# Will this change to a Trainium2 kernel pass its check?

The kernel runs 3 model parts in a row (pythia1b, helium, granmoe) on the 8 cores of one Trainium2 chip. It is written with Tile and Bass and kept as a source tree under src/, which a build step joins into one file. The check builds it, runs it in the instruction-level simulator with the race detector on, and compares the outputs with a reference. The source before the change passes.

## The change

~~~diff
--- a/src/schedule.py
+++ b/src/schedule.py
@@ -76,7 +76,6 @@
     rotation.emit(k)
     with Section(k) as s:
         down.grid(k, s, LATE, EVEN)
-    k.x.probe(p.probe[:], p.part[LATE][0][:, 0, 0:32], (1, 2, 3, 4, 5, 6, 7))
     k.x.scatter_parts(p.recv[LATE][0][:], p.part[LATE][0][:])
     with Section(k) as s:
         down.tiles(k, s, LATE, ODD)
@@ -120,6 +119,7 @@
         made = gate.products(k, s, gains, between)
         gate.finish(k, s, made, totals[2])
         nc.scalar.preload_act_table(ACT.Sqrt)
+    k.x.probe(p.probe[:], k.he.w_down[3][:, 0, 0:32], (1, 2, 3, 4, 5, 6, 7))
     rows.send(k, p.late_rows, p.rows[LATE])
     with Section(k) as s:
         down.early(k, s, 0, range(6, 8))
~~~

## Review

The change moves the probe call in src/schedule.py from before scatter_parts to a later point before rows.send, and it now reads k.he.w_down[3] in place of p.part[LATE][0]. What does the schedule around both positions contain, and which names are in scope at each?

~~~text
$ cat -n src/schedule.py | sed -n '1,80p'
1	from src.common import rows, setup, warm
2	from src.common.exchange import Exchange
3	from src.common.kernel import Kernel
4	from src.common.names import ACT, ENG
5	from src.common.order import Section, wait
6	from src.granmoe import keys, load as granmoe_load, mix as granmoe_mix, norm as granmoe_norm, output, project as granmoe_project
7	from src.granmoe import rotation, scores as granmoe_scores
8	from src.granmoe.plan import Plan as GranmoePlan
9	from src.helium import down as helium_down, fold as helium_fold, gate, load as helium_load, norm as helium_norm
10	from src.helium.plan import Plan as HeliumPlan
11	from src.pythia1b import down, fold, load, mix, norm, project, scores, tables, up
12	from src.pythia1b.config import EARLY, LATE
13	from src.pythia1b.plan import Plan as PythiaPlan
14	EVEN, ODD = range(0, 16, 2), range(1, 16, 2)
15	def run(tc, ins, outs):
16	    k = Kernel(tc, ins, outs)
17	    setup.place(k)
18	    k.py, k.he, k.gr = PythiaPlan(k), HeliumPlan(k), GranmoePlan(k)
19	    targets = [*k.py.recv[LATE], *k.py.recv[EARLY], *k.py.y, k.gr.y1, *k.he.recv, k.he.recv24, k.gr.recv, k.py.rows[EARLY], k.py.probe]
20	    with tc.manual_schedule():
21	        setup.early(k)
22	        first_loads(k)
23	        k.x = Exchange(k, [t[:] for t in targets] + [t[:, :, :, :] for t in (k.py.late_rows, k.he.all_rows)] + [k.py.all_first_rows[:, :, :]], 40)
24	        first_rows(k)
25	        attention_and_late_rows(k)
26	        late_exchange(k)
27	        granmoe(k, helium(k))
28	        ends(k)
29	        k.x.close()
30	    k.arena.close()
31	def first_loads(k):
32	    with Section(k) as s:
33	        load.rows(k, s)
34	        k.nc.scalar.preload_act_table(ACT.Sqrt)
35	        k.stream.batch(s, k.small[5], load.angles(k) + granmoe_load.angles(k), k.nc.scalar)
36	        k.stream.batch(s, k.small[0], k.vectors[0].loads(), k.nc.sync)
37	        k.stream.batch(s, k.small[1], k.vectors[1].loads(), k.nc.sync)
38	        wait(k.nc.gpsimd, k.mark["x", 2])
39	        s.frees(k.pool.up(k.nc.gpsimd.memset(k.py.seen[:], 0.0)), k.py.seen)
40	def first_rows(k):
41	    load.own_columns(k)
42	    with Section(k) as s:
43	        for name, marks in zip(("w_k", "w_q", "w_v"), (k.stream.run(s, w) for w in load.projections(k))):
44	            for i, mark in enumerate(marks):
45	                k.mark[name, i] = mark
46	        k.stream.run(s, load.weights(k))
47	        vectors, more = norm.emit(k, s)
48	        project.emit(k, s, vectors, more)
49	def attention_and_late_rows(k):
50	    p = k.py
51	    with Section(k) as s:
52	        k.stream.run(s, helium_load.gate_up(k, 0, range(4)))
53	        more = helium_load.gate_up(k, 0, range(4, 8), 1)
54	        k.stream.run(s, more[:4], 4)
55	        k.stream.run(s, more[4:], 2)
56	        rest = scores.emit(k, s)
57	        k.nc.scalar.preload_act_table(ACT.Gelu_apprx_tanh)
58	        late = up.Late(k, s)
59	        late.steps(2)
60	        project.turn_values(k, s)
61	        for one in rest:
62	            scores.divide(k, s, *one)
63	        late.steps(2)
64	        mix.turn(k, s, LATE)
65	        late.steps(2)
66	        mix.values(k, s, LATE)
67	        late.steps(1)
68	        mix.turn(k, s, EARLY)
69	        late.steps(1)
70	        mix.values(k, s, EARLY)
71	        late.finish()
72	        s.frees(k.mark["scores"], p.q, p.k)
73	    with Section(k) as s:
74	        tables.residual(k, s)
75	        rotation.spread(k, s)
76	    rotation.emit(k)
77	    with Section(k) as s:
78	        down.grid(k, s, LATE, EVEN)
79	    k.x.probe(p.probe[:], p.part[LATE][0][:, 0, 0:32], (1, 2, 3, 4, 5, 6, 7))
80	    k.x.scatter_parts(p.recv[LATE][0][:], p.part[LATE][0][:])
~~~

The change moves the probe call within src/schedule.py. Which sections, sends and waits stand before and after the new position, and what comes after the probe that could need it earlier?

~~~text
$ cat -n src/schedule.py | sed -n '81,160p'
81	    with Section(k) as s:
82	        down.tiles(k, s, LATE, ODD)
83	    k.x.scatter_parts(p.recv[LATE][1][:], p.part[LATE][1][:])
84	def late_exchange(k):
85	    p = k.py
86	    with Section(k) as s:
87	        first = up.product(k, s, EARLY, 0)
88	        fold.late(k, s, 0)
89	        up.finish(k, s, EARLY, 0, *first)
90	        up.tiles(k, s, EARLY, (1, 2, 3))
91	        fold.late(k, s, 1)
92	    for j in range(2):
93	        k.x.gather_tiles(p.y[j][:], p.own[LATE][j][:])
94	def helium(k):
95	    nc, p = k.nc, k.py
96	    with Section(k) as s:
97	        more = [(k, s, EARLY, f, *up.product(k, s, EARLY, f)) for f in range(4, 8)]
98	        done, gains = more[-1][-1], []
99	        for which, rest in ((range(0, 2), more[:3]), (range(2, 4), more[3:]), (range(4, 8), [])):
100	            gains += helium_norm.gains(k, s, 0, which)
101	            for one in rest:
102	                up.finish(*one)
103	        odd_weights(k, s, gains[0], done)
104	        nc.scalar.preload_act_table(ACT.Sqrt)
105	        wait(nc.scalar, done)
106	        totals = [helium_norm.squares(k, s, 0)]
107	        keys.pad(k, s)
108	        k.stream.run(s, granmoe_load.cache(k, "k", 6) + granmoe_load.projections(k) + granmoe_load.cache(k, "v", 6))
109	        def odd_rows():
110	            gains.extend(helium_norm.gains(k, s, 1))
111	            totals.append(helium_norm.squares(k, s, 1, totals[0]))
112	        between = {4: lambda _: early_tile(k, s, 0),
113	                   5: lambda _: early_tile(k, s, 1),
114	                   6: lambda _: early_tile(k, s, 2),
115	                   7: lambda _: (odd_rows(), early_tile(k, s, 3)),
116	                   9: lambda _: totals.append(helium_norm.root(k, s, totals[1])),
117	                   10: lambda _: rows.turn(k, s, p.own[LATE], (0, 1), p.rows[LATE], p.rows[LATE][:, :, 0]),
118	                   11: lambda mark: (output.zeros(k, s, mark), early_tile(k, s, 4)),
119	                   12: lambda _: early_tile(k, s, 5)}
120	        made = gate.products(k, s, gains, between)
121	        gate.finish(k, s, made, totals[2])
122	        nc.scalar.preload_act_table(ACT.Sqrt)
123	    rows.send(k, p.late_rows, p.rows[LATE])
124	    with Section(k) as s:
125	        down.early(k, s, 0, range(6, 8))
126	    k.x.scatter_parts(p.recv[EARLY][0][:], p.part[EARLY][0][:])
127	    with Section(k) as s:
128	        down.early(k, s, 1, range(4))
129	        helium_down.grid(k, s)
130	    k.x.scatter_parts(k.he.recv24[:], k.he.part24[:])
131	    with Section(k) as s:
132	        helium_down.tiles(k, s, (8, 10), (nc.scalar,))
133	        turned = keys.pairs(k, s, range(6))
134	        fold.early_on_dve(k, s, 0)
135	        helium_down.tiles(k, s, (12, 14), (nc.scalar,))
136	        turned += keys.pairs(k, s, range(6, 12))
137	        helium_down.tiles(k, s, (9,))
138	        helium_fold.last_rows(k, s)
139	    k.x.send(k.gr.y1[:], k.he.own24[:], repeat="R p t -> S p R t")
140	    k.x.scatter_parts(k.he.recv[0][:], k.he.part[0][:])
141	    with Section(k) as s:
142	        helium_down.tiles(k, s, range(11, 16, 2))
143	    k.x.scatter_parts(k.he.recv[1][:], k.he.part[1][:])
144	    return turned
145	def early_tile(k, s, j):
146	    wait(k.nc.tensor, k.mark["hid", EARLY, 7])
147	    down.early(k, s, 0, (j,))
148	def odd_weights(k, s, here, up_done):
149	    wait(k.nc.sync, here)
150	    marks = k.stream.run(s, helium_load.gate_up(k, 1))
151	    for half in range(2):
152	        k.mark["weights", 8 + 4 * half] = marks[2 * half:2 * half + 2]
153	    wait(k.nc.sync, up_done)
154	    k.stream.run(s, helium_load.down(k) + granmoe_load.output(k))
155	def granmoe(k, turned):
156	    p, he, out = k.py, k.he, k.outs
157	    scalar = k.nc.scalar
158	    granmoe_project.seen(k)
159	    with Section(k) as s:
160	        rows.turn_half(k, s, p.own[EARLY][0], p.first_rows, scalar)
~~~

The diff names probe, w_down and late_rows without showing where they are defined. Where in src/ are probe and its tile defined and used, and which lines name w_down?

~~~text
$ grep -rnE 'probe|w_down' src
src/main.py:9:        "pythia1b_w_up": cols, "pythia1b_b_up": (SPLIT,), "pythia1b_w_down": rows,
src/main.py:10:        "helium_w_gate": cols, "helium_w_up": cols, "helium_w_down": rows,
src/schedule.py:19:    targets = [*k.py.recv[LATE], *k.py.recv[EARLY], *k.py.y, k.gr.y1, *k.he.recv, k.he.recv24, k.gr.recv, k.py.rows[EARLY], k.py.probe]
src/schedule.py:79:    k.x.probe(p.probe[:], p.part[LATE][0][:, 0, 0:32], (1, 2, 3, 4, 5, 6, 7))
src/common/exchange.py:36:    def probe(self, dst, src, order):
src/pythia1b/down.py:10:    return pairs + [(p.w_down[f // 2][:, f % 2, cols], p.hid[half][f][:, rows]) for f in range(FF_TILES)]
src/pythia1b/down.py:13:    s.frees(done, p.w_o, *p.w_down, p.mix[half], *p.hid[half])
src/pythia1b/plan.py:15:        self.w_down = [a("mlp", 8192 * (5 + i), f"w_down{i}", [P, 2, 2048], BF, (0, 10)) for i in range(4)]
src/pythia1b/plan.py:51:        self.probe = a("small", 896, "probe", [P, 8, 32], BF, (0, 11))
src/pythia1b/load.py:31:    return loads + [(t, t[:], tiles(w("w_down")[256 * i:256 * i + 256, :])) for i, t in enumerate(p.w_down)]
src/helium/down.py:8:    return [(p.w_down[f // 2][0:n, f % 2, d * P:(d + 1) * P], p.hid[f][0:n]) for f, n in enumerate(FF)]
src/helium/down.py:24:    s.frees(done, *p.w_down, *p.hid)
src/helium/down.py:40:    s.frees(done, *p.w_down, *p.hid)
src/helium/plan.py:8:        self.w_down = [a("mlp", 8192 * (1 + i), f"h_w_down{i}", [P, 2, 2048], BF, (8, 9)) for i in range(3)]
src/helium/plan.py:9:        self.w_down.append(a("mlp", 32768, "h_w_down3", [P, 1, 2048], BF, (8, 9)))
src/helium/load.py:8:    p, w = k.he, k.ins["helium_w_down"]
src/helium/load.py:9:    loads = [(p.w_down[i], p.w_down[i][:], tiles(w[256 * i:256 * i + 256, :])) for i in range(3)]
src/helium/load.py:10:    return loads + [(p.w_down[3], p.w_down[3][0:112, 0, :], w[768:880, :])]
~~~

The new probe follows gate.finish and stands ahead of rows.send. Line 10 of src/helium/load.py loads partitions 0:112 of h_w_down3, while the diff reads [:, 0, 0:32]. Open hazards: a read of unwritten partitions, a read before the load, the old tile's bytes, and probe counts in the exchange. What does src/common/exchange.py do with the source and the order?

~~~text
$ cat -n src/common/exchange.py | sed -n '1,80p'
1	from concourse import bass
2	from concourse.replica_groups import get_cc_xor_peer_info
3	from src.common.names import CORES, ENG
4	ALL = [list(range(CORES))]
5	ARMS = 128
6	class Exchange:
7	    def __init__(self, k, targets, slots):
8	        self.k = k
9	        self.guard = k.tc.collective(replica_groups=ALL, shared_outs=targets, sems=slots)
10	        self.cc = self.guard.__enter__()
11	        self.slot = 0
12	    def close(self):
13	        self.guard.__exit__(None, None, None)
14	    def send(self, dst, src, **pattern):
15	        sem = self.cc.sems[self.slot]
16	        self.slot += 1
17	        inc = self.cc.remote_dma_broadcast_einops(dst, src, remote_sem=sem, **pattern)
18	        self.cc.wait_inc(sem, inc, acquire=[dst])
19	    def scatter_parts(self, dst, src):
20	        self.send(dst, src, rearrange="R p S t -> S p R t")
21	    def gather_tiles(self, dst, src):
22	        self.send(dst, src, repeat="R p t -> S p R t")
23	    def send_home(self, whole, pairs):
24	        sem = self.cc.sems[self.slot]
25	        self.slot += 1
26	        for arm in self.k.tc.SwitchCoreId([ENG.Pool], n=ARMS):
27	            rank = arm.logical % CORES
28	            if rank:
29	                peer = get_cc_xor_peer_info(arm.logical, rank)
30	                to = dict(rid=peer.peer_routing_id, pnc=peer.peer_pid, write_sem=sem.sem)
31	                pieces = [([bass.Src(src)], [bass.Dst(dst, **to)]) for dst, src in pairs(rank)]
32	                self.cc.remote_dma_fused([bass.RemoteDMATransfer(dma_engine_mask=peer.peer_dma_mask, pieces=pieces)])
33	            else:
34	                masks = (get_cc_xor_peer_info(arm.logical + r, r).peer_dma_mask for r in range(1, CORES))
35	                self.cc.wait_inc(sem, sum(mask.bit_count() for mask in masks), acquire=whole)
36	    def probe(self, dst, src, order):
37	        sems = [None] + [self.cc.sems[self.slot + i] for i in range(7)]
38	        self.slot += 7
39	        for arm in self.k.tc.SwitchCoreId([ENG.Pool], n=ARMS):
40	            rank = arm.logical % CORES
41	            if rank:
42	                peer = get_cc_xor_peer_info(arm.logical, rank)
43	                to = dict(rid=peer.peer_routing_id, pnc=peer.peer_pid, write_sem=sems[rank].sem)
44	                self.cc.remote_dma_fused([bass.RemoteDMATransfer(dma_engine_mask=peer.peer_dma_mask, pieces=[([bass.Src(src)], [bass.Dst(dst[:, rank], **to)])])])
45	            else:
46	                masks = [get_cc_xor_peer_info(arm.logical + r, r).peer_dma_mask for r in range(1, CORES)]
47	                for r in order:
48	                    self.cc.wait_inc(sems[r], masks[r - 1].bit_count(), acquire=[dst], block_collective=True)
49	    def at_home(self, *engines):
50	        for arm in self.k.tc.SwitchCoreId(engines, n=ARMS):
51	            if arm.logical % CORES == 0:
52	                yield
~~~

The mlp region holds p.w_down tiles at 8192 * (5 + i) and h_w_down3 at 32768. Which other tiles does the source place in mlp, and with which live ranges?

~~~text
$ grep -rnE '"mlp"' src
src/common/arena.py:7:    "mlp": 73728,
src/pythia1b/plan.py:13:        self.w_o = a("mlp", 0, "w_o", [P, 2, 2048], BF, (0, 10))
src/pythia1b/plan.py:14:        self.w_up = [a("mlp", 8192 * (1 + i), f"w_up{i}", [P, 4, 1024], BF, (0, 6)) for i in range(4)]
src/pythia1b/plan.py:15:        self.w_down = [a("mlp", 8192 * (5 + i), f"w_down{i}", [P, 2, 2048], BF, (0, 10)) for i in range(4)]
src/pythia1b/plan.py:55:        self.rows = [a("mlp", 20480, "rows01", [Q, 8, 256], BF, (10, 11)), a("small", 8448, "rows1", [Q, 2, 1, 256], BF, (6, 11))]
src/granmoe/plan.py:13:        self.w_o = a("mlp", 36864, "g_w_o", [P, 1024], BF, (8, 10))
src/helium/plan.py:8:        self.w_down = [a("mlp", 8192 * (1 + i), f"h_w_down{i}", [P, 2, 2048], BF, (8, 9)) for i in range(3)]
src/helium/plan.py:9:        self.w_down.append(a("mlp", 32768, "h_w_down3", [P, 1, 2048], BF, (8, 9)))
src/helium/plan.py:25:        self.rows = [a("mlp", 8192 + 512 * j, f"h_rows{j}", [96, 2, 1, P], BF, (10, 11)) for j in range(2)]
~~~

FF bounds the readers in src/helium/down.py to n partitions, and src/helium/load.py line 10 fills partitions 0:112; src/pythia1b/plan.py line 14 shows w_up3 on the same bytes from offset 32768. How does the arena decide ownership by phase?

~~~text
$ cat -n src/common/arena.py | sed -n '1,70p'
1	from concourse import mybir
2	from src.common.names import BF, F32
3	REGIONS = {
4	    "const": 2752,
5	    "late": 12288,
6	    "small": 12064,
7	    "mlp": 73728,
8	    "early": 61504,
9	    "hm": 12352,
10	    "att": 14592,
11	    "hid": 6144,
12	    "part": 12288,
13	    "tail": 5120,
14	}
15	class Arena:
16	    def __init__(self, nc):
17	        self.nc = nc
18	        self.base, at = (nc.sbuf_base + 31) // 32 * 32, 0
19	        self.guard = nc.sbuf_tensor("arena", [128, sum(REGIONS.values())], mybir.dt.uint8)
20	        self.guard.__enter__()
21	        self.start = {}
22	        for name, size in REGIONS.items():
23	            self.start[name] = at
24	            at += size
25	        self.placed = []
26	    def close(self):
27	        self.guard.__exit__(None, None, None)
28	    def place(self, region, at, name, shape, dtype, phases):
29	        size = {BF: 2, F32: 4}[dtype]
30	        for n in shape[1:]:
31	            size *= n
32	        assert at % 32 == 0 and at + size <= REGIONS[region], (name, at, size, REGIONS[region])
33	        lo = self.start[region] + at
34	        for other, a, b, life in self.placed:
35	            if lo < b and a < lo + size:
36	                assert phases[0] > life[1] or life[0] > phases[1], f"{name} {phases} meets {other} {life}"
37	        self.placed.append((name, lo, lo + size, phases))
38	        return self.nc.alloc_sbuf_tensor_at(name, shape, dtype, offset=self.base + lo)
~~~

The arena asserts alignment, the region's size and, for tiles that share bytes, disjoint phase intervals. A second question is what Section does at entry and exit. Does leaving a Section make Pool wait for the streamed loads, or does it only collect frees?

~~~text
$ cat -n src/common/order.py | sed -n '1,70p'
1	class Count:
2	    def __init__(self, tc, name):
3	        self.name, self.sem = name, tc.alloc_semaphore(name)
4	        self.n = 0
5	        self.entry = 0
6	        self.seen = {}
7	    def up(self, inst, after=None, by=1):
8	        if after is not None and after[1] > after[0].entry:
9	            inst.wait_op(after[0].sem, after[1] - after[0].entry, "sem-ge")
10	        inst.then_inc(self.sem, by)
11	        self.n += by
12	        return self, self.n
13	def flat(marks):
14	    for mark in marks:
15	        if isinstance(mark, list):
16	            yield from flat(mark)
17	        elif mark is not None:
18	            yield mark
19	def wait(engine, *marks):
20	    for mark in flat(marks):
21	        count, value = mark
22	        if value > count.entry and value > count.seen.get(engine, 0):
23	            engine.wait_ge(count.sem, value - count.entry)
24	            count.seen[engine] = value
25	class Section:
26	    def __init__(self, k):
27	        self.k, self.done, self.last, self.constants = k, {}, {}, {}
28	    def __enter__(self):
29	        for count in self.k.counts:
30	            count.entry = count.n
31	            count.seen = {}
32	        self.guard = self.k.tc.tile_critical(done=self.done)
33	        self.guard.__enter__()
34	        self.banks = {}
35	        self.k.section = self
36	        return self
37	    def frees(self, mark, *tensors):
38	        count, value = mark
39	        assert value > count.entry, "a mark from before this section"
40	        for t in tensors:
41	            before = self.last.get((t.name, count.name))
42	            self.last[t.name, count.name] = (count, max(value, before[1] if before else 0), t)
43	    def __exit__(self, *exc):
44	        if exc[0] is None:
45	            for bank in self.banks.values():
46	                for mark in flat([bank.free]):
47	                    if mark[1] > mark[0].entry:
48	                        self.frees(mark, bank.tensor)
49	            for count, value, t in self.last.values():
50	                self.done.setdefault((count.sem, value - count.entry), []).append(t[:])
51	            for count in self.k.counts:
52	                if count.n > count.entry:
53	                    self.done.setdefault((count.sem, count.n - count.entry), [])
54	            if self.done:
55	                self.done[next(iter(self.done))].extend(t[:] for t in self.constants.values())
56	            self.k.section = None
57	        return self.guard.__exit__(*exc)
~~~

Section exit puts into done the mark values with the freed tensors, an entry for each count that rose in the section, and the constants. The loads of h_w_down go through k.stream.run in src/schedule.py line 154. Which semaphores, queue and marks does the stream use for each load, and when does it register the tile?

~~~text
$ cat -n src/common/stream.py | sed -n '1,60p'
1	from src.common.order import Count, wait
2	LANES = 8
3	class Stream:
4	    def __init__(self, k):
5	        self.nc = k.nc
6	        self.lanes = [Count(k.tc, f"lane{i}") for i in range(LANES)]
7	        self.marks = []
8	    def load(self, s, tensor, dst, src, depth=LANES):
9	        queue = self.nc.sync
10	        wait(queue, *(self.marks[-n] for n in {depth, LANES} if n <= len(self.marks)))
11	        mark = self.lanes[len(self.marks) % LANES].up(queue.dma_start(out=dst, in_=src), by=16)
12	        self.marks.append(mark)
13	        s.frees(mark, tensor)
14	        return mark
15	    def batch(self, s, count, loads, queue):
16	        for _, dst, src in loads:
17	            mark = count.up(queue.dma_start(out=dst, in_=src), by=16)
18	        s.frees(mark, *(tensor for tensor, _, _ in loads))
19	        return mark
20	    def run(self, s, loads, depth=LANES):
21	        return [self.load(s, tensor, dst, src, depth) for tensor, dst, src in loads]
~~~

stream.load attaches the mark. A read of partitions that the load leaves unwritten is a hazard for the new source. Which lines of the library state how unwritten or stale SBUF is detected?

~~~text
$ grep -rnE 'uninit|stale|unwritten|never written|not written' lib/concourse
(library or docs, not printed)
~~~

The search on unwritten memory found check_uninitialized_reads in lib/concourse/timeline_sim.py line 176. The plain stubs of the Rust interpreter may state the rule on foreign bytes. Which lines of lib/concourse/bass_interp_rust.pyi mention initialisation or tensors that own bytes?

~~~text
$ grep -rnE '[Ii]nitiali[sz]ed|another tensor|other tensor|NaN|poison|garbage' lib/concourse/bass_interp_rust.pyi
(library or docs, not printed)
~~~

The comment at line 462 of lib/concourse/bass_interp_rust.pyi gives the default of the read check: it raises where the bytes were not written or belong to another tensor. It also names an off state. Does the source write h_w_down3 anywhere besides src/helium/load.py line 10, through a memset, a host mark or a lifted check?

~~~text
$ grep -rnE 'w_down3|w_down\[3\]|he\.w_down|mark_init|uninit|helium_load\.down' src
src/schedule.py:154:    k.stream.run(s, helium_load.down(k) + granmoe_load.output(k))
src/helium/plan.py:9:        self.w_down.append(a("mlp", 32768, "h_w_down3", [P, 1, 2048], BF, (8, 9)))
src/helium/load.py:10:    return loads + [(p.w_down[3], p.w_down[3][0:112, 0, :], w[768:880, :])]
~~~

The grep of the stub pointed to lines 453 to 465 of lib/concourse/bass_interp_rust.pyi. Does the rule there cover DMA sources and hold per byte and partition, and where can it be off?

~~~text
$ cat -n lib/concourse/bass_interp_rust.pyi | sed -n '440,485p'
(library or docs, not printed)
~~~

The grep shows src/helium/load.py line 10 as the one writer of h_w_down3, for partitions 0:112. The library stub, lines 461 to 463, describes a read check that is on by default: it raises if the bytes read are unwritten or were written last through a different tensor. The same comment has the check switched off where a run does not test the values of its data. What does the check report for the probe's read of all 128 partitions?

## Verdict

1. The change moves the probe after the gate section and changes its source from p.part[LATE][0] to h_w_down3[:, 0, 0:32], all 128 partitions.
2. Unwritten or foreign bytes: src/helium/load.py line 10 writes partitions 0:112. A grep over src/ shows no other writer. Matmul readers slice 0:n (src/helium/down.py line 8). Partitions 112 to 127 at mlp offset 32768 are shared with w_up3, placed at 8192 * 4 = 32768 by src/pythia1b/plan.py line 14. With the stub's read check on, as by default, bytes whose last writer is a different tensor raise, and src/common/exchange.py line 44 sends the whole source. This hazard fires.
3. Read before load: stream.load frees the tile with the lane mark (stream.py line 13) and Section.__exit__ puts it in done, so a send after the section is likely ordered; the handling of done was not read.
4. Blocking: exchange.py lines 45 to 48 wait on Pool for seven peers. The peers' sends stand at the same place, and earlier gathers were issued before them. A cycle is unlikely, but this stays open.
5. Counts: slots are taken in one common order at trace time, exchange.py lines 15, 24 and 37, so a shift by seven is alike on every core.
6. The heaviest risk is step 2; it likely ends as a bad read.

Forecast: bad read.

## The check

~~~text
tile_stack_pythia1b_helium_granmoe.py: 49 modules, 1708 lines
E   concourse.bass_interp.WorkerFailure: Worker process crashed during simulation: 2 (exit code 1), 3 (exit code 1), 4 (exit code 1), 5 (exit code 1), 6 (exit code 1), 7 (exit code 1), 8 (exit code 1)
E   Worker 2 raised RuntimeError: Attempt to read data for sbuf tensor timed_kernel/h_w_down3_202 (id: 115) accessed memory that's potentially conflicting with
E     - timed_kernel/w_up3_115 (debug: Some(OpDebugInfo(OpDebugInfoData { op_name: None, tensorizer_id: None, filename: Some("tile_stack_pythia1b_helium_granmoe.py"), lineno: Some(104), bass_funcname: Some("common_arena__Arena.place"), kernel_name: Some("test_tile_stack_pythia1b_helium_granmoe:timed_kernel"), 
E    [len(self.mem_ids) = 172]
E   caused by RuntimeError: in instruction I-2210: OpDebugInfo(OpDebugInfoData { op_name: None, tensorizer_id: None, filename: Some("tile_stack_pythia1b_helium_granmoe.py"), lineno: Some(57), bass_funcname: Some("common_exchange__Exchange.probe"), kernel_name: Some("test_tile_stack_pythia1b_helium_granmoe:timed_kernel"), 
E   (The other workers' errors are in this exception's `raised`, and on stderr.)
1 failed
~~~

## Finding the cause

The check raised a read of h_w_down3 conflicting with w_up3, in common_exchange__Exchange.probe, so step 2 of the trace fired. Do the other workers in check.log name the same tensor and instruction, or is there a second fault?

~~~text
$ grep -rnE 'Worker [2-8] raised|Attempt to|RaceCondition|SemaphoreRace|in instruction' check.log
17:RuntimeError: in instruction I-2212: OpDebugInfo(OpDebugInfoData { op_name: None, tensorizer_id: None, filename: Some("tile_stack_pythia1b_helium_granmoe.py"), lineno: Some(57), bass_funcname: Some("common_exchange__Exchange.probe"), kernel_name: Some("test_tile_stack_pythia1b_heli
33:RuntimeError: Attempt to read data for sbuf tensor timed_kernel/h_w_down3_202 (id: 115) accessed memory that's potentially conflicting with
37:RuntimeError: in instruction I-2210: OpDebugInfo(OpDebugInfoData { op_name: None, tensorizer_id: None, filename: Some("tile_stack_pythia1b_helium_granmoe.py"), lineno: Some(57), bass_funcname: Some("common_exchange__Exchange.probe"), kernel_name: Some("test_tile_stack_pythia1b_heli
53:RuntimeError: Attempt to read data for sbuf tensor timed_kernel/h_w_down3_202 (id: 115) accessed memory that's potentially conflicting with
57:RuntimeError: in instruction I-2202: OpDebugInfo(OpDebugInfoData { op_name: None, tensorizer_id: None, filename: Some("tile_stack_pythia1b_helium_granmoe.py"), lineno: Some(57), bass_funcname: Some("common_exchange__Exchange.probe"), kernel_name: Some("test_tile_stack_pythia1b_heli
73:RuntimeError: Attempt to read data for sbuf tensor timed_kernel/h_w_down3_202 (id: 115) accessed memory that's potentially conflicting with
77:RuntimeError: in instruction I-2200: OpDebugInfo(OpDebugInfoData { op_name: None, tensorizer_id: None, filename: Some("tile_stack_pythia1b_helium_granmoe.py"), lineno: Some(57), bass_funcname: Some("common_exchange__Exchange.probe"), kernel_name: Some("test_tile_stack_pythia1b_heli
93:RuntimeError: Attempt to read data for sbuf tensor timed_kernel/h_w_down3_202 (id: 115) accessed memory that's potentially conflicting with
97:RuntimeError: in instruction I-2199: OpDebugInfo(OpDebugInfoData { op_name: None, tensorizer_id: None, filename: Some("tile_stack_pythia1b_helium_granmoe.py"), lineno: Some(57), bass_funcname: Some("common_exchange__Exchange.probe"), kernel_name: Some("test_tile_stack_pythia1b_heli
113:RuntimeError: Attempt to read data for sbuf tensor timed_kernel/h_w_down3_202 (id: 115) accessed memory that's potentially conflicting with
117:RuntimeError: in instruction I-2201: OpDebugInfo(OpDebugInfoData { op_name: None, tensorizer_id: None, filename: Some("tile_stack_pythia1b_helium_granmoe.py"), lineno: Some(57), bass_funcname: Some("common_exchange__Exchange.probe"), kernel_name: Some("test_tile_stack_pythia1b_hel
133:RuntimeError: Attempt to read data for sbuf tensor timed_kernel/h_w_down3_202 (id: 115) accessed memory that's potentially conflicting with
[cut]
~~~

The matching lines of check.log, as far as printed before the cut, hold six reads of h_w_down3 and six instruction lines in common_exchange__Exchange.probe, and no race entry. Does the kernel pass at the new position when the probe reads h_w_down2, which src/helium/load.py line 9 loads over its full extent?

The message names h_w_down3 as the tensor read and w_up3 as the one whose bytes were met, in Exchange.probe. Both tiles start at mlp offset 32768: src/helium/plan.py line 9 gives it, and src/pythia1b/plan.py line 14 gives 8192 * 4. The one load of h_w_down3, src/helium/load.py line 10, writes partitions 0:112, so partitions 112 to 127 keep bytes last written through w_up3. The matmul readers stop at n partitions (src/helium/down.py line 8). The probe line that the change added takes [:, 0, 0:32], all 128 partitions, and src/common/exchange.py line 44 sends them all. No missing wait is needed to explain this. The load of h_w_down2 in line 9 fills the whole tile.

~~~diff
--- a/src/schedule.py
+++ b/src/schedule.py
@@ -119,7 +119,7 @@
         made = gate.products(k, s, gains, between)
         gate.finish(k, s, made, totals[2])
         nc.scalar.preload_act_table(ACT.Sqrt)
-    k.x.probe(p.probe[:], k.he.w_down[3][:, 0, 0:32], (1, 2, 3, 4, 5, 6, 7))
+    k.x.probe(p.probe[:], k.he.w_down[2][:, 0, 0:32], (1, 2, 3, 4, 5, 6, 7))
     rows.send(k, p.late_rows, p.rows[LATE])
     with Section(k) as s:
         down.early(k, s, 0, range(6, 8))
~~~

The kernel likely passes: the probe keeps its new place and its helium weight source, and it reads bytes that the load of h_w_down2 wrote on all 128 partitions. The remaining doubt is the Pool wait of the probe at its new place, which did not run to its end in the last check.

~~~text
tile_stack_pythia1b_helium_granmoe.py: 49 modules, 1708 lines
Relative error of output 0 in the simulator: 3.685e-03
Relative error of output 1 in the simulator: 4.500e-03
Relative error of output 2 in the simulator: 4.597e-03
1 passed
~~~

## Why

The probe line that the change added in src/schedule.py sends h_w_down3[:, 0, 0:32], all 128 partitions, but the load in src/helium/load.py line 10 writes partitions 0:112. The tile starts at mlp offset 32768, where src/pythia1b/plan.py line 14 also places w_up3 for earlier phases. The check reported a read of h_w_down3 in Exchange.probe that met bytes of w_up3. With the probe kept at its new place and its source changed to h_w_down2, which line 9 loads in full, the kernel passed; so the new position alone does not fail. The runs did not try h_w_down3 cut to partitions 0:112. In these runs the probe failed where its source took in partitions not written through the tile it read, and held where all of them had been.

Read before the verdict: src/schedule.py:1-80, src/schedule.py:81-160, src/common/exchange.py:1-80, src/common/arena.py:1-70, src/common/order.py:1-70, src/common/stream.py:1-60, lib/concourse/bass_interp_rust.pyi:440-485.
